# Will this change to a Trainium2 kernel pass its check?

The kernel runs 3 model parts in a row (pe, gru, lumina) on the 8 cores of one Trainium2 chip. It is written with Tile and Bass and kept as a source tree under src/, which a build step joins into one file. The check builds it, runs it in the instruction-level simulator with the race detector on, and compares the outputs with a reference. The source before the change passes.

## The change

~~~diff
--- a/src/common/arena.py
+++ b/src/common/arena.py
@@ -12,8 +12,6 @@
         self.used = used
     def __getitem__(self, name):
         self.used.add(name)
-        return super().__getitem__(name)
-    def read(self, name):
         return super().__getitem__(name)
 class Arena:
     def __init__(self, nc):
--- a/src/gru/load.py
+++ b/src/gru/load.py
@@ -26,5 +26,5 @@
         k["gb_ol"].append(stream.load(sp, t["gb_ol"][32 * g : 32 * g + 32, :], ins["gru_b_o"][at : at + c.OUT_W].partition_broadcast(32)))
     return k
 def last_rows(nc, t, stream):
-    return [stream.load(nc.sync, t["gxl"][32 * g : 32 * g + 32, :], t.read("y_g")[64:96, c.OUT_W * (g % 2) : c.OUT_W * (g % 2) + c.OUT_W]) for g in range(4)]
+    return [stream.load(nc.sync, t["gxl"][32 * g : 32 * g + 32, :], t["y_g"][64:96, c.OUT_W * (g % 2) : c.OUT_W * (g % 2) + c.OUT_W]) for g in range(4)]
 
--- a/src/gru/out.py
+++ b/src/gru/out.py
@@ -25,7 +25,8 @@
     v = nc.vector
     for ticket in tk["gb_o"] + tk["gb_ol"] + tk["gxl"]:
         stream.need(v, ticket)
-    s.rs.up(v.tensor_tensor(out=t["gyp"][:, :], in0=t.read("y_g")[0:64, 0:768], in1=t["gb_o"][:, :], op=ALU.add))
+    s.y0.wait(v, 1)
+    s.rs.up(v.tensor_tensor(out=t["gyp"][:, :], in0=t["y_g"][0:64, 0:768], in1=t["gb_o"][:, :], op=ALU.add))
     s.rs.up(v.tensor_tensor(out=t["gxl"][:, :], in0=t["gxl"][:, :], in1=t["gb_ol"][:, :], op=ALU.add))
 def add_early(nc, a, t, s):
     s.rs.wait(nc.vector, 1)
--- a/src/gru/section.py
+++ b/src/gru/section.py
@@ -8,19 +8,21 @@
 FREES = (5, 11, 17, 19)
 def section(tc, a, t, k, ins, stream, tk, every):
     nc = tc.nc
-    s = Sems(tc, "g", own="ho fin", pe="pb pt pr pz pn pe pl dn fm ht bt", act="r z n hl da kp", dve="dv h t1 t2 zh om on hm yp yl fy y st fi fo hr rs",
+    s = Sems(tc, "g", own="ho fin", pe="pb pt pr pz pn pe pl dn fm ht bt yr", act="r z n hl da kp y0", dve="y1 dv h t1 t2 zh om on hm yp yl fy y st fi fo hr rs",
              pool="rv rp")
     done = {}
     a.used.clear()
     with tc.tile_critical(name="gru", done=done):
-        tk["gxl"] = load.last_rows(nc, t, stream)
         e = iter(range(mlp.M))
         for b in range(3):
             drive.all_rows(nc, a, t, s, stream, tk, b)
         drive.first_state(nc, a, t, k, s, stream, tk)
         for b in range(3, 6):
             drive.all_rows(nc, a, t, s, stream, tk, b)
-        down_e(nc, a, t, s, e, 5)
+        s.da.wait(nc.tensor, 2)
+        s.dv.wait(nc.tensor, 3)
+        mlp.turn_back(nc, a, t, k, s)
+        down_e(nc, a, t, s, e, 3)
         for gate in (0, 2, 1):
             drive.share(nc, a, t, s, stream, tk, 0, gate)
         for step in range(c.STEPS):
@@ -39,18 +41,10 @@
             recur.turn_state(nc, a, t, k, s, step, "on")
             down_e(nc, a, t, s, e, 2 if step + 1 < c.STEPS else 0)
         out.last(nc, a, t, s)
-        tk |= {"lw_o": [], "lw_gu": []}
-        for part in range(3):
-            s.dn.wait(nc.sync, part + 1)
-            tk["lw_o"] += l_load.w_o(nc, t, ins, stream, part)
-            if part < 2:
-                s.hm.wait(nc.sync, 2 * part + 3)
-                tk["lw_gu"].append(l_load.gate_up(nc, t, ins, stream, part))
-        s.dn.wait(nc.sync, 4)
-        tk |= l_load.rows(nc, t, every, stream)
         recur.store_rest(nc, a, t, s, 0)
         for b in (1, 3, 5):
             drive.store_all(nc, a, t, s, b)
+        mlp.store_rows(nc, a, t, s, 0)
         for step in range(c.STEPS):
             if step:
                 recur.keep(nc, t, s, step)
@@ -62,6 +56,19 @@
         recur.store_main(nc, a, t, s, 0)
         for b in (0, 2, 4):
             drive.store_all(nc, a, t, s, b)
+        mlp.store_rows(nc, a, t, s, 1)
+        s.y0.wait(nc.sync, 1)
+        s.y1.wait(nc.sync, 1)
+        tk["gxl"] = load.last_rows(nc, t, stream)
+        tk |= {"lw_o": [], "lw_gu": []}
+        for part in range(3):
+            s.dn.wait(nc.sync, part + 1)
+            tk["lw_o"] += l_load.w_o(nc, t, ins, stream, part)
+            if part < 2:
+                s.hm.wait(nc.sync, 2 * part + 3)
+                tk["lw_gu"].append(l_load.gate_up(nc, t, ins, stream, part))
+        s.dn.wait(nc.sync, 4)
+        tk |= l_load.rows(nc, t, every, stream)
         for step in range(c.STEPS):
             recur.products(nc, a, t, s, step)
             recur.store_main(nc, a, t, s, step + 1)
--- a/src/pe/front.py
+++ b/src/pe/front.py
@@ -7,19 +7,19 @@
 def names(op, *numbers):
     return " ".join(f"{op}{n}" for n in numbers)
 LAST = attention.PER * len(attention.BLOCKS)
-PE = """H14 T0 H8 T1 H5 c0 H3 T2 B K0 c1 T3 Q0 c2 T4 x0 V0 c3 T5 c4 T6 K1 c5 T7 T8 y0 K2 T9 x1 V1 k0 q0
+PE = """H6 A H8 T0 H8 T1 H5 c0 H3 T2 B K0 c1 T3 Q0 c2 T4 x0 V0 c3 T5 c4 T6 K1 c5 T7 T8 y0 K2 T9 x1 V1 k0 q0
         K3 x2 V2a x3 V2b k1 k2 s0 Q1a V3a s1 s2 w0 Q1b k3 s3 w1 V3b y1 q1 s4 w2 V4 w3 s5 w4 s6 w5 Q2a s7 s8 w6 Q2b
         s9 w7 y2 s10 w8 q2 s11 w9
         """ + " ".join(f"s{n + 2} w{n}" for n in range(10, LAST - 2)) + f" w{LAST - 2} w{LAST - 1}"
 ACT = "T0 T1 c0 W T2 B K0 c1 T3 Q0 c2 T4 V0 c3 T5 c4 T6 K1 c5 T7 T8 K2 T9 V1 K3 V2 e0 e1 e2 Q1 e3 V3 e4 V4 e5 e6 e7 Q2 " + names("e", *range(8, LAST))
-DVE = """S0 G0 N0 S1 G1 S2 N1 G2 A W N2 S3 G3 S4 N3 G4 S5 x0 N4 G5 S6 X0 N5 G6 S7 N6 G7 S8 N7 G8 S9 N8 G9 y0 x1 N9
+DVE = """S0 G0 A N0 S1 G1 S2 N1 G2 W N2 S3 G3 S4 N3 G4 S5 x0 N4 G5 S6 X0 N5 G6 S7 N6 G7 S8 N7 G8 S9 N8 G9 y0 x1 N9
          Y0 X1 x2 k0 x3 X2 q0 X3 Z0 k1 k2 k3 y1 q1 Y1 Z1 d0 y2 Y2 Z2 q2 d1 d2 d3 d4"""
 POOL = "R0 R1 D0 R2 D1 R3 D2 R4 D3 R5 D4 R6 D5 R7 R8 R9"
 TURNS = Turns(pe=PE, act=ACT, dve=DVE)
 UNIT = {"K": 0, "Q": 1, "k": 0, "q": 1, "x": 0, "y": 1, "X": 0, "Y": 1}
 def section(tc, a, t, k, ins, stream):
     nc, tk = tc.nc, {}
-    s = Sems(tc, "pf", own="ws fg fin", pe="bm tr ct pj rt nr pv st2 po fl qt", act="be ht cs qb vv ex ln qs",
+    s = Sems(tc, "pf", own="ws fg fin", pe="gt bm tr ct pj rt nr pv st2 po fl qt", act="be ht cs qb vv ex ln qs",
              dve="vec st ag hr t1 qc ro sq nk kb bd cl fm rc nd", pool="ve rs cd bz")
     def pe(order):
         for op, i, part in steps(order):
@@ -30,6 +30,8 @@
                 ln_a.transpose(nc, a, t, k, s, i)
             elif op == "B":
                 ln_a.biases(nc, a, t, s, stream, tk)
+            elif op == "A":
+                ln_a.turn_vectors(nc, a, t, s, stream, tk)
             elif op == "H":
                 warm(nc, a, t, i, 7)
             elif op in "xy":
@@ -70,7 +72,7 @@
             elif op == "N":
                 ln_a.normalize(nc, t, s, i)
             elif op == "A":
-                ln_a.gain(nc, t, s, stream, tk)
+                ln_a.gain(nc, a, t, s)
             elif op == "W":
                 ln_a.scale_weights(nc, t, s, stream, tk, nc.vector, range(4, 8))
             elif op in "xy":
@@ -95,11 +97,11 @@
     with tc.tile_critical(name="pe_front", done=done):
         tk.update(l_load.cond(nc, t, ins, stream))
         tk.update(load.first(nc, t, ins, stream))
-        load.tables(nc, t, ins, stream, tk, nc.gpsimd, 0)
+        for j in range(2):
+            load.tables(nc, t, ins, stream, tk, nc.gpsimd, j)
         pe("H6 M")
         mod.silu(nc, a, t, s)
         nc.scalar.preload_act_table_set("natural_log_exp_and_others")
-        load.tables(nc, t, ins, stream, tk, nc.scalar, 1)
         tk.update(load.second(nc, t, s, ins, stream, tk))
         tk.update(l_load.modulation(nc, t, ins, stream))
         s.bz.up(nc.gpsimd.memset(t["bvrow"][:, :], 0.0))
--- a/src/pe/ln_a.py
+++ b/src/pe/ln_a.py
@@ -3,14 +3,22 @@
 from src.pe import config as c
 AF = mybir.ActivationFunctionType
 ALU = mybir.AluOpType
-def gain(nc, t, s, stream, tk):
-    stream.need(nc.vector, tk["gb"][0])
-    s.vec.up(nc.vector.tensor_copy(t["gain"][:, :], t["gb_a"][:, 0, :]))
+def turn_vectors(nc, a, t, s, stream, tk):
+    for j, ticket in enumerate(tk["gb"]):
+        stream.need(nc.tensor, ticket)
+        for ch in range(c.K):
+            last = nc.tensor.matmul(a.bank(5, 1, at=8 * j + ch), lhsT=t["gb_row"][:, j, ch :: c.K], rhs=t["ones"][0:1, 0:1], start=True, stop=True, skip_group_check=True)
+    s.gt.up(last)
+def gain(nc, a, t, s):
+    s.gt.wait(nc.vector, 1)
+    nc.vector.tensor_copy(t["gain"][:, :], a.bank(5, 8))
+    s.vec.up(nc.vector.tensor_copy(t["gb_a"][:, :], a.bank(5, 8, at=8)))
 def biases(nc, a, t, s, stream, tk):
     pe = nc.tensor
-    for ticket in [tk["gb"][1]] + tk["w"] + tk["b"]:
+    for ticket in tk["w"] + tk["b"]:
         stream.need(pe, ticket)
-    b_a, one = t["gb_a"][:, 1, :], t["ones"][0:1, 0:1]
+    s.vec.wait(pe, 1)
+    b_a, one = t["gb_a"], t["ones"][0:1, 0:1]
     for m in range(2):
         for ch in range(c.K):
             pe.matmul(a.bank(6, 1, at=m), lhsT=t["wraw"][:, m, ch, :], rhs=b_a[:, ch : ch + 1], start=ch == 0, stop=False)
--- a/src/pe/load.py
+++ b/src/pe/load.py
@@ -11,7 +11,7 @@
         k["x", i] = stream.load(sp, t["x"][:, i, :], x[:, i, :])
         for m, name in weights.get(i, ()):
             k["w"].append(stream.load(sp, t["wraw"][:, m, :, :], ins[name].rearrange("(p j) n -> p j n", j=8)))
-    k["gb"] = [stream.load(act, t["gb_a"][:, j, :], ins[name].rearrange("(p j) -> p j", j=8)) for j, name in enumerate(("pe_g_a", "pe_b_a"))]
+    k["gb"] = [stream.load(act, t["gb_row"][:, j, :], ins[name][:].partition_broadcast(1)) for j, name in enumerate(("pe_g_a", "pe_b_a"))]
     k["b"] = [stream.load(act, t["braw"][:, j, :], ins[name][:].partition_broadcast(1)) for j, name in enumerate(("pe_b_q", "pe_b_k", "pe_b_v"))]
     return k
 def own_rows(nc, t, ins):
--- a/src/pe/mlp.py
+++ b/src/pe/mlp.py
@@ -35,16 +35,20 @@
     s.dn.wait(nc.vector, i + 1)
     s.xm.wait(nc.vector, 2)
     s.yt.up(nc.vector.scalar_tensor_tensor(t["gxT"][:, ch, :], g_part(a, i), t["vec"][:, 48 + ch : 49 + ch], t["xT"][:, ch, :], ALU.mult, ALU.add))
-def turn_back(nc, a, t, k, s, which):
-    s.ge.wait(nc.tensor, M)
-    for i in which:
-        ch = CHUNKS[i]
-        s.yt.wait(nc.tensor, i + 1)
-        last = nc.tensor.transpose(a.bank_bf(4, 128, rows=slice(0, 96), at=128 * ch), t["gxT"][:, ch, :], k.ident)
-    s.yr.up(last)
-def store_rows(nc, a, t, s):
-    s.yr.wait(nc.scalar, s.yr.count())
-    s.y.up(nc.scalar.copy(t["y_g"][:, :], a.bank_bf(4, 1024, rows=slice(0, 96))))
+ROW_BANKS = (5, 7)
+def turn_back(nc, a, t, k, s):
+    for ch in range(8):
+        last = nc.tensor.transpose(a.bank_bf(ROW_BANKS[ch // 4], 128, rows=slice(0, 96), at=128 * (ch % 4)), t["gxT"][:, ch, :], k.ident)
+        if ch % 4 == 3:
+            s.yr.up(last)
+def store_rows(nc, a, t, s, half):
+    eng = nc.vector if half else nc.scalar
+    s.yr.wait(eng, half + 1)
+    out, ps = t["y_g"][:, 512 * half : 512 * half + 512], a.bank_bf(ROW_BANKS[half], 512, rows=slice(0, 96))
+    if half:
+        s.y1.up(eng.tensor_copy(out, ps))
+    else:
+        s.y0.up(eng.copy(out, ps))
 def down_e(nc, a, t, i):
     for n in range(2):
         last = nc.tensor.matmul(a.bank(6, rows=slice(64 * n, 64 * n + 64)), lhsT=t["hid"][:, i, 96:160], rhs=t["w_down"][:, i, 512 * n : 512 * n + 512], start=i == 0, stop=False, skip_group_check=True)
--- a/src/pe/mlp_section.py
+++ b/src/pe/mlp_section.py
@@ -6,7 +6,7 @@
 from src.pe import ln_m, mlp
 def section(tc, a, t, k, ins, stream, tk, every):
     nc = tc.nc
-    s = Sems(tc, "pm", own="ge yt y fin", pe="mt gt lt lp up dn yr", pool="ld", dve="mc lf lw lc se gm xm lq ls lb lf2")
+    s = Sems(tc, "pm", own="ge yt fin", pe="mt gt lt lp up dn", pool="ld", dve="mc lf lw lc se gm xm lq ls lb lf2")
     done = {}
     a.used.clear()
     with tc.tile_critical(name="pe_mlp", done=done):
@@ -31,10 +31,8 @@
         s.lc.wait(nc.tensor, 1)
         for i in range(8):
             mlp.down_g(nc, a, t, s, stream, tk, i)
-        mlp.turn_back(nc, a, t, k, s, range(8))
         for m in range(mlp.M):
             mlp.gelu(nc, a, t, s, m)
-        mlp.store_rows(nc, a, t, s)
         tables.duplicate(nc, t, s, stream, tk)
         s.gm.up(nc.vector.memset(t["gh0"][:, :], 0.0))
         ln_m.residual(nc, a, t, s)
@@ -47,5 +45,5 @@
         for i in range(8):
             fold.projections(nc, t, s, stream, tk, range(3 * i, 3 * i + 3) if i < 2 else range(i + 4, i + 5))
             mlp.finish_g(nc, a, t, s, i)
-        close(nc, a, s, done, "dve act pe pool", [(s.ge, ["hid"]), (s.yt, ["gxT", 0, 1]), (s.y, ["y_g", 2])], [every])
+        close(nc, a, s, done, "dve act pe pool", [(s.ge, ["hid", 2]), (s.yt, ["gxT", 0, 1])], [every])
 
--- a/src/pe/out.py
+++ b/src/pe/out.py
@@ -2,14 +2,11 @@
 from src.pe import config as c
 def buffers(nc):
     return nc.dram_tensor("y0_g", [c.ROWS - c.FIRST, c.D], BF), nc.dram_tensor("y0_e", [c.FIRST, c.D], BF)
-def sends_g(t, buf):
-    place = lambda rank: buf[:, :].rearrange("(t r i) f -> r t i f", t=6, r=8)[rank]
-    return [(place, t["y_g"][:, :])]
-def sends_e(t, buf):
-    place = lambda rank: buf[:, :].rearrange("(r m) (n f) -> r n m f", r=8, n=2)[rank]
-    return [(place, t["y_e"][:, :])]
-def store_g(nc, bufs, out, here):
-    return nc.sync.dma_start(out=out[c.FIRST :, :], in_=bufs[0][:, :], cond=here)
-def store_e(nc, bufs, out, here):
-    return nc.sync.dma_start(out=out[0 : c.FIRST, :], in_=bufs[1][:, :], cond=here)
+def sends(t, bufs):
+    g = lambda rank: bufs[0][:, :].rearrange("(t r i) f -> r t i f", t=6, r=8)[rank]
+    e = lambda rank: bufs[1][:, :].rearrange("(r m) (n f) -> r n m f", r=8, n=2)[rank]
+    return [(g, t["y_g"][:, :]), (e, t["y_e"][:, :])]
+def store(nc, bufs, out, here):
+    return (nc.sync.dma_start(out=out[c.FIRST :, :], in_=bufs[0][:, :], cond=here),
+            nc.sync.dma_start(out=out[0 : c.FIRST, :], in_=bufs[1][:, :], cond=here))
 
--- a/src/pe/plan.py
+++ b/src/pe/plan.py
@@ -16,7 +16,8 @@
     "vec": ("D", 3136, (128, 64), F32),
     "lbd": ("D", 3776, (128, 8), F32),
     "gain": ("D", 3328, (128, 8), F32),
-    "gb_a": ("D", 3424, (128, 2, 8), BF),
+    "gb_a": ("D", 3424, (128, 8), BF),
+    "gb_row": ("D", 39936, (1, 2, 1024), BF),
     "mv": ("D", 3456, (128, 16, 2), F32),
     "rs": ("D", 3584, (128, 16), F32),
     "beff": ("D", 3648, (128, 4), F32),
--- a/src/schedule.py
+++ b/src/schedule.py
@@ -44,23 +44,22 @@
     mlp_section.section(tc, a, t, k, ins, stream, tk, every)
     tc.no_sync_barrier()
     y0, y1 = pe_out.buffers(nc), gru_out.buffer(nc)
-    to_first(tc, pe_out.sends_g(t, y0[0]), [y0[0][:, :]], "y0")
-    tc.no_sync_barrier()
     def before_norm():
         tc.no_sync_barrier()
         gru_section.section(tc, a, t, k, ins, stream, tk, every)
     arrived = exchange.gather(tc, t["hn_all"][:, :, :, :], t["hn_own"][:, :, :], "R p q i -> S p R q i", hold=True, body=before_norm)
-    order.behind(tc, pe_out.store_g(nc, y0, outs[0], pid == 0), arrived, "as below")
     tc.no_sync_barrier()
-    to_first(tc, pe_out.sends_e(t, y0[1]) + gru_out.sends(t, y1), [y0[1][:, :], y1[:, :]], "y1")
+    to_first(tc, pe_out.sends(t, y0), [x[:, :] for x in y0], "y0")
     flag = l_true_max.load_flag(nc, t)
     def before_heads():
         sections.attend(tc, a, t, k, ins, stream, tk)
         l_true_max.again(tc, a, t, k, flag)
     exchange.scatter(tc, [(t["lrecv"][:, :, :, :], t["lsend"][:, :, :, :])], "R p S n i -> S p R n i", before_heads)
+    to_first(tc, gru_out.sends(t, y1), [y1[:, :]], "y1")
+    tc.no_sync_barrier()
     sections.project(tc, a, t, k, ins, stream, tk)
     arrived = exchange.gather(tc, t["lh2_all"][:, :, :, :], t["lh2_own"][:, :, :], "R p q i -> S p R q i")
-    for store in (pe_out.store_e(nc, y0, outs[0], pid == 0), nc.sync.dma_start(out=outs[1][:, :], in_=y1[:, :], cond=pid == 0)):
+    for store in (*pe_out.store(nc, y0, outs[0], pid == 0), nc.sync.dma_start(out=outs[1][:, :], in_=y1[:, :], cond=pid == 0)):
         order.behind(tc, store, arrived, "output stores run beside the layers' work, not beside the exchanges")
     sums = lambda u, body: exchange.scatter(tc, [(t[f"lpr{u}"][:, :], t[f"lps{u}"][:, :])], "R (S i) f -> S (R i) f", body)
     here = pid == 0, pid_act == 0
~~~

## Review

How does src/gru/section.py order its instructions, and where does the moved last_rows line stand?

~~~text
$ cat -n src/gru/section.py | sed -n '1,80p'
1	from src.common.sems import Sems, close
2	from src.common.warm import warm
3	from src.gru import config as c
4	from src.gru import drive, load, out, recur
5	from src.lumina import fold, ln
6	from src.lumina import load as l_load
7	from src.pe import mlp
8	FREES = (5, 11, 17, 19)
9	def section(tc, a, t, k, ins, stream, tk, every):
10	    nc = tc.nc
11	    s = Sems(tc, "g", own="ho fin", pe="pb pt pr pz pn pe pl dn fm ht bt", act="r z n hl da kp", dve="dv h t1 t2 zh om on hm yp yl fy y st fi fo hr rs",
12	             pool="rv rp")
13	    done = {}
14	    a.used.clear()
15	    with tc.tile_critical(name="gru", done=done):
16	        tk["gxl"] = load.last_rows(nc, t, stream)
17	        e = iter(range(mlp.M))
18	        for b in range(3):
19	            drive.all_rows(nc, a, t, s, stream, tk, b)
20	        drive.first_state(nc, a, t, k, s, stream, tk)
21	        for b in range(3, 6):
22	            drive.all_rows(nc, a, t, s, stream, tk, b)
23	        down_e(nc, a, t, s, e, 5)
24	        for gate in (0, 2, 1):
25	            drive.share(nc, a, t, s, stream, tk, 0, gate)
26	        for step in range(c.STEPS):
27	            for gate in (0, 2, 1):
28	                recur.state_share(nc, a, t, s, stream, tk, step, gate)
29	            if step + 1 < c.STEPS:
30	                drive.share(nc, a, t, s, stream, tk, step + 1, 0)
31	                down_e(nc, a, t, s, e, 1)
32	                drive.share(nc, a, t, s, stream, tk, step + 1, 2)
33	                warm(nc, a, t, 1)
34	            else:
35	                out.early(nc, a, t, s, stream, tk)
36	            recur.turn_state(nc, a, t, k, s, step, "zh")
37	            if step + 1 < c.STEPS:
38	                drive.share(nc, a, t, s, stream, tk, step + 1, 1)
39	            recur.turn_state(nc, a, t, k, s, step, "on")
40	            down_e(nc, a, t, s, e, 2 if step + 1 < c.STEPS else 0)
41	        out.last(nc, a, t, s)
42	        tk |= {"lw_o": [], "lw_gu": []}
43	        for part in range(3):
44	            s.dn.wait(nc.sync, part + 1)
45	            tk["lw_o"] += l_load.w_o(nc, t, ins, stream, part)
46	            if part < 2:
47	                s.hm.wait(nc.sync, 2 * part + 3)
48	                tk["lw_gu"].append(l_load.gate_up(nc, t, ins, stream, part))
49	        s.dn.wait(nc.sync, 4)
50	        tk |= l_load.rows(nc, t, every, stream)
51	        recur.store_rest(nc, a, t, s, 0)
52	        for b in (1, 3, 5):
53	            drive.store_all(nc, a, t, s, b)
54	        for step in range(c.STEPS):
55	            if step:
56	                recur.keep(nc, t, s, step)
57	            recur.gates(nc, a, t, s, step)
58	            recur.store_rest(nc, a, t, s, step + 1)
59	        for ticket in tk["gh0"]:
60	            stream.need(nc.vector, ticket)
61	        s.h.up(nc.vector.tensor_copy(t["gh"][:, :], t["gh0"][:, :]))
62	        recur.store_main(nc, a, t, s, 0)
63	        for b in (0, 2, 4):
64	            drive.store_all(nc, a, t, s, b)
65	        for step in range(c.STEPS):
66	            recur.products(nc, a, t, s, step)
67	            recur.store_main(nc, a, t, s, step + 1)
68	            if step == 3:
69	                out.residuals(nc, t, s, stream, tk)
70	        out.add_last(nc, a, t, s)
71	        s.yl.wait(nc.vector, 1)
72	        ln.stats(nc, t, s, t["gyl"][:, :])
73	        out.add_early(nc, a, t, s)
74	        down_e(nc, a, t, s, e, 5)
75	        ln.mix(nc, a, t, k, s, 2)
76	        ln.unmix(nc, a, t, s, 2)
77	        ln.rstd(nc, t, k, s)
78	        ln.normalize_first(nc, t, s)
79	        down_e(nc, a, t, s, e, 5)
80	        ln.transpose(nc, a, t, k, s, t["lh1"], 2, 3)
~~~

Lines 9 to 80 show the order: last_rows stood first at line 16. How does src/gru/drive.py use banks and the semaphores da and dv, since the new turn_back waits on da 2 and dv 3 before writing banks 5 and 7?

~~~text
$ cat -n src/gru/drive.py | sed -n '1,80p'
1	from src.gru import config as c
2	R, Z, N = 0, 1, 2
3	BLOCK, BANKS = 384, (0, 1, 2, 5, 7, 3)
4	def rows(g):
5	    return slice(32 * g, 32 * g + 32)
6	def selectors(nc, t, k, s):
7	    s.se.up(nc.vector.memset(t["gsel"][:, :, :], 0.0))
8	    s.se.wait(nc.vector, 1)
9	    nc.vector.memset(t["gsel"][96:97, :, :], 1.0)
10	    s.se.up(nc.vector.tensor_copy(t["gsel"][0:96, :, 0:16], k.ident[0:96, 0:96].rearrange("p (t i) -> p t i", t=c.STEPS)))
11	def all_rows(nc, a, t, s, stream, tk, b):
12	    pe = nc.tensor
13	    if b == 0:
14	        for ticket in tk["w_in"]:
15	            stream.need(pe, ticket)
16	    if b == 5:
17	        s.hm.wait(pe, 1)
18	    at = BLOCK * b
19	    out = a.bank(BANKS[b], BLOCK, rows=slice(0, 96))
20	    for q in range(c.K):
21	        last = pe.matmul(out, lhsT=t["gxT"][:, q, :], rhs=t["w_in"][:, q, at : at + BLOCK], start=q == 0, stop=q == c.K - 1)
22	    s.pb.up(last)
23	def driven(t, at, w):
24	    return t["gdrz"][:, at : at + w] if at < 1536 else t["gdn"][:, at - 1536 : at - 1536 + w]
25	def store_all(nc, a, t, s, b):
26	    src, out = a.bank(BANKS[b], BLOCK, rows=slice(0, 96)), driven(t, BLOCK * b, BLOCK)[0:96]
27	    if b % 2:
28	        s.pb.wait(nc.scalar, b + 1)
29	        s.da.up(nc.scalar.copy(out, src))
30	    else:
31	        s.pb.wait(nc.vector, b + 1)
32	        s.dv.up(nc.vector.tensor_copy(out, src))
33	def share(nc, a, t, s, stream, tk, step, gate):
34	    pe = nc.tensor
35	    for ticket in tk["gb"]:
36	        stream.need(pe, ticket)
37	    (s.r, s.z, s.t2)[gate].wait(pe, step)
38	    s.dv.wait(pe, gate + 1)
39	    s.da.wait(pe, gate + 1)
40	    for g in range(c.FOLD):
41	        pe.matmul(a.bank(gate, c.W, rows(g)), lhsT=t["gsel"][:, step, :], rhs=driven(t, c.D * gate + c.W * g, c.W), start=True, stop=gate == 2, skip_group_check=True)
42	def first_state(nc, a, t, k, s, stream, tk):
43	    for ticket in tk["gh0"]:
44	        stream.need(nc.tensor, ticket)
45	    s.h.wait(nc.tensor, 1)
46	    s.pt.up(turn(nc, a, t["gh0"], k, True, True))
47	def turn(nc, a, part, k, start, stop):
48	    nc.tensor.matmul(a.bank(3, 128), lhsT=part[:, 0:128], rhs=k.ident, start=start, stop=stop, skip_group_check=True)
49	    for half in range(2):
50	        last = nc.tensor.matmul(a.bank(4, 128, rows=slice(64 * half, 64 * half + 64)), lhsT=part[:, 128:192], rhs=k.ident, start=start, stop=stop, skip_group_check=True)
51	    return last
~~~

Lines 3, 25 to 32 of drive.py show that blocks 3 and 4 fill banks 5 and 7, emptied by da 2 and dv 3 if no other increments exist. The hazards are reuse of banks 5 and 7 while y_g is copied, and the gxl ticket order. Which banks does src/gru/recur.py take?

~~~text
$ cat -n src/gru/recur.py | sed -n '1,80p'
1	from concourse import mybir
2	from src.gru import config as c
3	from src.gru.drive import N, R, Z, rows, turn
4	AF = mybir.ActivationFunctionType
5	ALU = mybir.AluOpType
6	def state_share(nc, a, t, s, stream, tk, step, gate):
7	    pe = nc.tensor
8	    if step == 0 and gate == 0:
9	        for ticket in tk["w_back"]:
10	            stream.need(pe, ticket)
11	    if gate == 0:
12	        s.hm.wait(pe, step + 1)
13	        s.hl.wait(pe, 2 * step + 2)
14	    at = c.D * gate
15	    for q in range(c.K):
16	        for g in range(c.FOLD):
17	            out = a.bank(gate, c.W, rows(g), at=c.W if gate == 2 else 0)
18	            last = pe.matmul(out, lhsT=t["ghT"][:, step, q, :], rhs=t["w_back"][:, q, at + c.W * g : at + c.W * g + c.W],
19	                             start=gate == 2 and q == 0, stop=q == c.K - 1, skip_group_check=True)
20	    (s.pr, s.pz, s.pn)[gate].up(last)
21	def gates(nc, a, t, s, step):
22	    s.pr.wait(nc.scalar, step + 1)
23	    s.t1.wait(nc.scalar, step)
24	    s.r.up(nc.scalar.activation(t["gr"][:, :], a.bank(R, c.W), AF.Sigmoid))
25	    s.pz.wait(nc.scalar, step + 1)
26	    s.om.wait(nc.scalar, step)
27	    s.z.up(nc.scalar.activation(t["gz"][:, :], a.bank(Z, c.W), AF.Sigmoid))
28	    s.t2.wait(nc.scalar, step + 1)
29	    s.on.wait(nc.scalar, step)
30	    s.n.up(nc.scalar.activation(t["gn"][:, :], t["gt"][:, :], AF.Tanh))
31	def products(nc, a, t, s, step):
32	    v = nc.vector
33	    s.r.wait(v, step + 1)
34	    s.pn.wait(v, step + 1)
35	    s.n.wait(v, step)
36	    s.t1.up(v.tensor_tensor(out=t["gt"][:, :], in0=a.bank(N, c.W, at=c.W), in1=t["gr"][:, :], op=ALU.mult))
37	    s.t1.wait(v, step + 1)
38	    s.t2.up(v.tensor_tensor(out=t["gt"][:, :], in0=a.bank(N, c.W), in1=t["gt"][:, :], op=ALU.add))
39	    s.z.wait(v, step + 1)
40	    s.h.wait(v, step + 1)
41	    s.pt.wait(v, step + 1)
42	    s.zh.up(v.tensor_tensor(out=t["gzh"][:, :], in0=t["gz"][:, :], in1=t["gh"][:, :], op=ALU.mult))
43	    s.om.up(v.tensor_scalar(t["gom"][:, :], t["gz"][:, :], -1.0, 1.0, ALU.mult, ALU.add))
44	    s.n.wait(v, step + 1)
45	    s.om.wait(v, step + 1)
46	    s.on.up(v.tensor_tensor(out=t["gon"][:, :], in0=t["gom"][:, :], in1=t["gn"][:, :], op=ALU.mult))
47	def turn_state(nc, a, t, k, s, step, which):
48	    if which == "zh":
49	        s.zh.wait(nc.tensor, step + 1)
50	        turn(nc, a, t["gzh"], k, True, False)
51	    else:
52	        s.on.wait(nc.tensor, step + 1)
53	        s.pt.up(turn(nc, a, t["gon"], k, False, True))
54	def cut(x):
55	    return x.rearrange("p (g i) -> p g i", g=c.FOLD)
56	def store_main(nc, a, t, s, n):
57	    s.pt.wait(nc.vector, n + 1)
58	    if n < c.STEPS:
59	        s.hm.up(nc.vector.tensor_copy(t["ghT"][:, n, 0:4, :], cut(a.bank(3, 128))))
60	        if n:
61	            s.on.wait(nc.vector, n)
62	            s.h.up(nc.vector.tensor_tensor(out=t["gh"][:, :], in0=t["gzh"][:, :], in1=t["gon"][:, :], op=ALU.add))
63	    else:
64	        s.hm.up(nc.vector.tensor_copy(t["glast"][:, 0:4, 16:32], cut(a.bank(3, 128))[:, :, 0:16]))
65	def store_rest(nc, a, t, s, n):
66	    s.pt.wait(nc.scalar, n + 1)
67	    for half in range(2):
68	        p = slice(64 * half, 64 * half + 64)
69	        src = cut(a.bank(4, 128, rows=p))[:, half::2, :]
70	        if n < c.STEPS:
71	            s.hl.up(nc.scalar.copy(t["ghT"][p, n, 4:6, :], src))
72	        else:
73	            s.hl.up(nc.scalar.copy(t["glast"][p, 4:6, 16:32], src[:, :, 0:16]))
74	def keep(nc, t, s, n):
75	    s.hm.wait(nc.scalar, n + 1)
76	    s.hl.wait(nc.scalar, 2 * n + 2)
77	    src = t["ghT"][:, n, :, 0:16]
78	    out = t["gtr"][:, :, 16 * n - 16 : 16 * n] if n < 5 else t["glast"][:, :, 0:16]
79	    s.kp.up(nc.scalar.copy(out, src))
~~~

drive.py alone does not show who writes banks 5 and 7 after the new transposes. Which banks do out.early, out.last and the additions in src/gru/out.py take, and what do they wait for?

~~~text
$ cat -n src/gru/out.py | sed -n '1,60p'
1	from concourse import mybir
2	from src.common.arena import BF
3	from src.gru import config as c
4	ALU = mybir.AluOpType
5	HALVES = ((0, 512, 5), (512, 256, 7))
6	def early(nc, a, t, s, stream, tk):
7	    s.kp.wait(nc.tensor, 4)
8	    for ticket in tk["gw_o"]:
9	        stream.need(nc.tensor, ticket)
10	    for at, w, bank in HALVES:
11	        for q in range(c.K):
12	            last = nc.tensor.matmul(a.bank(bank, w, rows=slice(0, 64)), lhsT=t["gtr"][:, q, :], rhs=t["gw_o"][:, q, at : at + w], start=q == 0, stop=q == c.K - 1)
13	        s.pe.up(last)
14	def last(nc, a, t, s):
15	    s.kp.wait(nc.tensor, 5)
16	    s.hm.wait(nc.tensor, c.STEPS + 1)
17	    s.hl.wait(nc.tensor, 2 * c.STEPS + 2)
18	    s.r.wait(nc.tensor, c.STEPS)
19	    for q in range(c.K):
20	        for g in range(4):
21	            at = c.OUT_W * (g % 2)
22	            last = nc.tensor.matmul(a.bank(0, c.OUT_W, rows=slice(32 * g, 32 * g + 32)), lhsT=t["glast"][:, q, :], rhs=t["gw_o"][:, q, at : at + c.OUT_W], start=q == 0, stop=q == c.K - 1, skip_group_check=True)
23	    s.pl.up(last)
24	def residuals(nc, t, s, stream, tk):
25	    v = nc.vector
26	    for ticket in tk["gb_o"] + tk["gb_ol"] + tk["gxl"]:
27	        stream.need(v, ticket)
28	    s.rs.up(v.tensor_tensor(out=t["gyp"][:, :], in0=t.read("y_g")[0:64, 0:768], in1=t["gb_o"][:, :], op=ALU.add))
29	    s.rs.up(v.tensor_tensor(out=t["gxl"][:, :], in0=t["gxl"][:, :], in1=t["gb_ol"][:, :], op=ALU.add))
30	def add_early(nc, a, t, s):
31	    s.rs.wait(nc.vector, 1)
32	    for i, (at, w, bank) in enumerate(HALVES):
33	        s.pe.wait(nc.vector, i + 1)
34	        s.yp.up(nc.vector.tensor_tensor(out=t["gyp"][:, at : at + w], in0=a.bank(bank, w, rows=slice(0, 64)), in1=t["gyp"][:, at : at + w], op=ALU.add))
35	def add_last(nc, a, t, s):
36	    s.pl.wait(nc.vector, 1)
37	    s.rs.wait(nc.vector, 2)
38	    s.yl.up(nc.vector.tensor_tensor(out=t["gyl"][:, :], in0=a.bank(0, c.OUT_W), in1=t["gxl"][:, :], op=ALU.add))
39	def buffer(nc):
40	    return nc.dram_tensor("y1_all", [c.STEPS * 128, c.D], BF)
41	def sends(t, buf):
42	    rows = buf[:, :].rearrange("(t r i) f -> r t i f", t=c.STEPS, r=8)
43	    out = [(lambda rank: rows[rank, 0:4], t["gyp"][:, :])]
44	    for g in range(2):
45	        cols = slice(c.OUT_W * g, c.OUT_W * g + c.OUT_W)
46	        out.append((lambda rank, cols=cols: rows[rank, 4:6, :, cols], t["gyl"][32 * g : 32 * g + 32, :]))
47	    return out
~~~

Where does src/pe/plan.py place gain, gb_a and the neighbours of gb_row, and with what sizes?

~~~text
$ cat -n src/pe/plan.py | sed -n '1,70p'
1	from src.common.arena import BF, F32, I32
2	PLAN = {
3	    "x": ("A", 0, (128, 10, 1024), BF),
4	    "hT": ("A", 20480, (128, 8, 1280), BF),
5	    "wraw": ("A", 40960, (128, 3, 8, 128), BF),
6	    "wqkv": ("A", 47104, (128, 3, 8, 128), BF),
7	    "hrow0": ("A", 53248, (128, 1024), BF),
8	    "hrow1": ("A", 55296, (128, 1024), BF),
9	    "hrow2": ("D", 30720, (128, 1024), BF),
10	    "qk0": ("A", 57344, (128, 2, 1280), BF),
11	    "csrow": ("A", 62464, (128, 2, 10, 32), BF),
12	    "w_down": ("A", 0, (128, 32, 1024), BF),
13	    "w_up0": ("B", 0, (128, 8, 2048), BF),
14	    "w_up1": ("B", 32768, (128, 8, 2048), BF),
15	    "w_o": ("C", 0, (128, 8, 1024), BF),
16	    "vec": ("D", 3136, (128, 64), F32),
17	    "lbd": ("D", 3776, (128, 8), F32),
18	    "gain": ("D", 3328, (128, 8), F32),
19	    "gb_a": ("D", 3424, (128, 2, 8), BF),
20	    "mv": ("D", 3456, (128, 16, 2), F32),
21	    "rs": ("D", 3584, (128, 16), F32),
22	    "beff": ("D", 3648, (128, 4), F32),
23	    "raw": ("D", 3680, (128, 2, 12), F32),
24	    "ksm": ("D", 3360, (128, 16), F32),
25	    "fm": ("D", 3808, (128, 8), F32),
26	    "flag": ("D", 3840, (1, 1), I32),
27	    "fmx": ("D", 2912, (128, 2, 3), F32),
28	    "cosT": ("D", 4096, (128, 1280), BF),
29	    "sinT": ("D", 6656, (128, 1280), BF),
30	    "Q": ("D", 9216, (128, 1280), BF),
31	    "K": ("D", 11776, (128, 1280), BF),
32	    "csdup": ("D", 19456, (128, 2, 10, 128), BF),
33	    "V": ("D", 14336, (128, 10, 192), BF),
34	    "bvrow": ("D", 18176, (128, 128), BF),
35	    "braw": ("D", 28672, (1, 3, 128), BF),
36	    "sq0": ("D", 25600, (128, 512), BF),
37	    "sq1": ("D", 26624, (128, 512), BF),
38	    "rope_tmp": ("D", 32768, (128, 2, 512), BF),
39	    "PT": ("D", 19456, (128, 3, 1024), BF),
40	    "nmx": ("D", 27648, (128, 10, 2), BF),
41	    "nmT": ("D", 28160, (128, 256), BF),
42	    "rc": ("D", 30720, (128, 2, 256), F32),
43	    "cl": ("D", 61440, (128, 2, 256), F32),
44	    "send": ("D", 34816, (128, 8, 160), BF),
45	    "recv": ("D", 37376, (128, 8, 160), BF),
46	    "xo_g": ("D", 39936, (96, 1024), BF),
47	    "xo_e": ("D", 41984, (128, 512), BF),
48	    "ls_a": ("D", 43008, (128, 1024), BF),
49	    "b_down": ("D", 46848, (1, 1024), BF),
50	    "b_o": ("D", 49152, (1, 1024), BF),
51	    "ls_m": ("D", 53248, (1, 1024), BF),
52	    "xb_g": ("D", 55296, (96, 1024), F32),
53	    "xb_e": ("D", 59392, (128, 512), F32),
54	    "h2T": ("D", 61440, (128, 8, 160), BF),
55	    "ones": ("D", 64000, (128, 128), BF),
56	    "vrow": ("D", 64256, (64, 128), BF),
57	    "hid": ("D", 4096, (128, 32, 160), BF),
58	    "lb_o": ("D", 19456, (1, 1024), BF),
59	    "xT": ("D", 19456, (128, 8, 96), F32),
60	    "tmp_e": ("D", 16640, (128, 512), F32),
61	    "h2_g": ("D", 25600, (96, 1024), BF),
62	    "h2_e": ("D", 27648, (128, 512), BF),
63	    "y_g": ("D", 28672, (96, 1024), BF),
64	    "y_e": ("D", 30720, (128, 512), BF),
65	}
~~~

The diff puts gb_row in D from 39936, where xo_g starts too, and the bank 5 and 7 readers precede out.early through kp and hm. Which engine orders surround the new step A in src/pe/front.py?

~~~text
$ cat -n src/pe/front.py | sed -n '1,80p'
1	from src.common.sems import Sems, close
2	from src.common.turns import Turns, steps
3	from src.common.warm import warm
4	from src.lumina import load as l_load
5	from src.lumina import mod
6	from src.pe import attention, attention_true_max, ln_a, load, proj, qkv
7	def names(op, *numbers):
8	    return " ".join(f"{op}{n}" for n in numbers)
9	LAST = attention.PER * len(attention.BLOCKS)
10	PE = """H14 T0 H8 T1 H5 c0 H3 T2 B K0 c1 T3 Q0 c2 T4 x0 V0 c3 T5 c4 T6 K1 c5 T7 T8 y0 K2 T9 x1 V1 k0 q0
11	        K3 x2 V2a x3 V2b k1 k2 s0 Q1a V3a s1 s2 w0 Q1b k3 s3 w1 V3b y1 q1 s4 w2 V4 w3 s5 w4 s6 w5 Q2a s7 s8 w6 Q2b
12	        s9 w7 y2 s10 w8 q2 s11 w9
13	        """ + " ".join(f"s{n + 2} w{n}" for n in range(10, LAST - 2)) + f" w{LAST - 2} w{LAST - 1}"
14	ACT = "T0 T1 c0 W T2 B K0 c1 T3 Q0 c2 T4 V0 c3 T5 c4 T6 K1 c5 T7 T8 K2 T9 V1 K3 V2 e0 e1 e2 Q1 e3 V3 e4 V4 e5 e6 e7 Q2 " + names("e", *range(8, LAST))
15	DVE = """S0 G0 N0 S1 G1 S2 N1 G2 A W N2 S3 G3 S4 N3 G4 S5 x0 N4 G5 S6 X0 N5 G6 S7 N6 G7 S8 N7 G8 S9 N8 G9 y0 x1 N9
16	         Y0 X1 x2 k0 x3 X2 q0 X3 Z0 k1 k2 k3 y1 q1 Y1 Z1 d0 y2 Y2 Z2 q2 d1 d2 d3 d4"""
17	POOL = "R0 R1 D0 R2 D1 R3 D2 R4 D3 R5 D4 R6 D5 R7 R8 R9"
18	TURNS = Turns(pe=PE, act=ACT, dve=DVE)
19	UNIT = {"K": 0, "Q": 1, "k": 0, "q": 1, "x": 0, "y": 1, "X": 0, "Y": 1}
20	def section(tc, a, t, k, ins, stream):
21	    nc, tk = tc.nc, {}
22	    s = Sems(tc, "pf", own="ws fg fin", pe="bm tr ct pj rt nr pv st2 po fl qt", act="be ht cs qb vv ex ln qs",
23	             dve="vec st ag hr t1 qc ro sq nk kb bd cl fm rc nd", pool="ve rs cd bz")
24	    def pe(order):
25	        for op, i, part in steps(order):
26	            m = 2 * i + UNIT.get(op, 0)
27	            if op == "M":
28	                mod.turn_cond(nc, a, t, k, s, stream, tk)
29	            elif op == "T":
30	                ln_a.transpose(nc, a, t, k, s, i)
31	            elif op == "B":
32	                ln_a.biases(nc, a, t, s, stream, tk)
33	            elif op == "H":
34	                warm(nc, a, t, i, 7)
35	            elif op in "xy":
36	                qkv.norms(nc, a, t, k, s, TURNS, m)
37	            elif op == "c":
38	                qkv.table_block(nc, a, t, k, s, i)
39	            elif op == "V":
40	                qkv.values(nc, a, t, s, i, part)
41	            elif op in "KQ":
42	                qkv.project(nc, a, t, s, TURNS, m, part)
43	            elif op in "sw":
44	                (attention.scores if op == "s" else attention.weigh)(nc, a, t, s, TURNS, i)
45	            else:
46	                qkv.rotate(nc, a, t, k, s, TURNS, m)
47	    def act(order):
48	        for op, i, _ in steps(order):
49	            if op == "W":
50	                ln_a.scale_weights(nc, t, s, stream, tk, nc.scalar, range(4))
51	            elif op == "T":
52	                ln_a.evacuate(nc, a, t, s, i)
53	            elif op == "B":
54	                ln_a.store_biases(nc, a, t, s)
55	            elif op == "c":
56	                qkv.store_block(nc, a, t, s, i)
57	            elif op == "V":
58	                qkv.store_values(nc, a, t, s, i)
59	            elif op == "e":
60	                attention.exponentials(nc, a, t, s, i)
61	            else:
62	                qkv.add_bias(nc, a, t, s, TURNS, 2 * i + UNIT[op])
63	    def dve(order):
64	        for op, i, _ in steps(order):
65	            m = 2 * i + UNIT.get(op, 0)
66	            if op == "S":
67	                ln_a.stats(nc, t, s, stream, tk, i)
68	            elif op == "G":
69	                ln_a.aggregate(nc, t, s, i)
70	            elif op == "N":
71	                ln_a.normalize(nc, t, s, i)
72	            elif op == "A":
73	                ln_a.gain(nc, t, s, stream, tk)
74	            elif op == "W":
75	                ln_a.scale_weights(nc, t, s, stream, tk, nc.vector, range(4, 8))
76	            elif op in "xy":
77	                qkv.square(nc, t, s, TURNS, m)
78	            elif op in "XY":
79	                qkv.maximum(nc, a, t, s, TURNS, m)
80	            elif op == "Z":
~~~

What does the section do from line 80 on, and where do the loads stand?

~~~text
$ cat -n src/pe/front.py | sed -n '80,140p'
80	            elif op == "Z":
81	                qkv.bound(nc, t, s, TURNS, i)
82	            elif op == "d":
83	                attention.divide(nc, a, t, k, s, i)
84	            else:
85	                qkv.combine(nc, a, t, s, TURNS, m)
86	    def pool(order):
87	        for op, i, _ in steps(order):
88	            if op == "R":
89	                ln_a.rstd(nc, t, k, s, i)
90	            else:
91	                qkv.duplicate(nc, t, s, stream, tk, i)
92	    done = {}
93	    a.used.clear()
94	    attention_true_max.expect_to_skip(tc)
95	    with tc.tile_critical(name="pe_front", done=done):
96	        tk.update(l_load.cond(nc, t, ins, stream))
97	        tk.update(load.first(nc, t, ins, stream))
98	        load.tables(nc, t, ins, stream, tk, nc.gpsimd, 0)
99	        pe("H6 M")
100	        mod.silu(nc, a, t, s)
101	        nc.scalar.preload_act_table_set("natural_log_exp_and_others")
102	        load.tables(nc, t, ins, stream, tk, nc.scalar, 1)
103	        tk.update(load.second(nc, t, s, ins, stream, tk))
104	        tk.update(l_load.modulation(nc, t, ins, stream))
105	        s.bz.up(nc.gpsimd.memset(t["bvrow"][:, :], 0.0))
106	        pool(POOL)
107	        pe(PE)
108	        act(ACT)
109	        dve(DVE)
110	        attention.report(nc, a, t, s)
111	        s.pv.wait(nc.sync, 5)
112	        s.pj.wait(nc.sync, 7)
113	        tk["w_mod"].append(l_load.w_mod(nc, t, ins, stream, 2))
114	        s.ro.wait(nc.sync, 7)
115	        tk["w_down"] = load.down(nc, t, ins, stream, range(6, 8))
116	        close(nc, a, s, done, "dve act pe pool", [(s.fg, ["flag", "send"])])
117	    return tk
~~~

Which queue and which order bring in xo_g, xo_e, ls_a and gb_row in src/pe/load.py?

~~~text
$ cat -n src/pe/load.py | sed -n '1,70p'
1	from concourse import bass
2	from src.common import rope
3	from src.pe import config as c
4	VECS = (("pe_g_m", 0, 8), ("pe_b_m", 8, 8), ("pe_b_up", 16, 32), ("pe_ls_m", 48, 8), ("pe_b_down", 56, 8))
5	def first(nc, t, ins, stream):
6	    k = {"w": [], "cs": []}
7	    sp, act = nc.sync, nc.scalar
8	    x = ins["pe_x"].rearrange("(n p) d -> p n d", p=128)
9	    weights = {2: ((1, "pe_w_k"), (0, "pe_w_q")), 3: ((2, "pe_w_v"),)}
10	    for i in range(c.TILES):
11	        k["x", i] = stream.load(sp, t["x"][:, i, :], x[:, i, :])
12	        for m, name in weights.get(i, ()):
13	            k["w"].append(stream.load(sp, t["wraw"][:, m, :, :], ins[name].rearrange("(p j) n -> p j n", j=8)))
14	    k["gb"] = [stream.load(act, t["gb_a"][:, j, :], ins[name].rearrange("(p j) -> p j", j=8)) for j, name in enumerate(("pe_g_a", "pe_b_a"))]
15	    k["b"] = [stream.load(act, t["braw"][:, j, :], ins[name][:].partition_broadcast(1)) for j, name in enumerate(("pe_b_q", "pe_b_k", "pe_b_v"))]
16	    return k
17	def own_rows(nc, t, ins):
18	    pid = nc.gpsimd.partition_id()
19	    g = ins["pe_x"][c.FIRST :, :].rearrange("(t s) d -> t s d", t=c.STEPS)
20	    for s in range(c.STEPS):
21	        nc.gpsimd.dma_start(out=t["xo_g"][16 * s : 16 * s + 16, :], in_=g[s, bass.ds(pid * 16, 16), :])
22	    for n in range(2):
23	        nc.gpsimd.dma_start(out=t["xo_e"][64 * n : 64 * n + 64, :], in_=ins["pe_x"][bass.ds(pid * 64, 64), 512 * n : 512 * n + 512])
24	def tables(nc, t, ins, stream, tk, queue, j):
25	    tk["cs"] += rope.load(stream, queue, ins[("pe_cos", "pe_sin")[j]], t["csrow"], j, ((0, 4), (512, 4), (1024, 2)))
26	def second(nc, t, s, ins, stream, tk):
27	    k = {}
28	    for ticket in tk["w"] + tk["cs"] + tk["gb"] + tk["b"]:
29	        stream.need(nc.sync, ticket)
30	    k["vec"] = [stream.load(nc.sync, t["vrow"][row : row + n, :], ins[name].rearrange("(c p) -> c p", p=128)) for name, row, n in VECS]
31	    k["ls_a"] = stream.load(nc.sync, t["ls_a"][:, :], ins["pe_ls_a"][:].partition_broadcast(128))
32	    w_o, w_up = (ins[n].rearrange("(c p) n -> p c n", p=128) for n in ("pe_w_o", "pe_w_up"))
33	    k["w_o"] = [stream.load(nc.sync, t["w_o"][:, 4 * m : 4 * m + 4, :], w_o[:, 4 * m : 4 * m + 4, :]) for m in range(2)]
34	    for half in range(2):
35	        k["w_up", half] = [stream.load(nc.sync, t[f"w_up{half}"][:, 2 * m : 2 * m + 2, :], w_up[:, 2 * m : 2 * m + 2, 2048 * half : 2048 * half + 2048]) for m in range(4)]
36	    k["row"] = {x: stream.load(nc.sync, t[x][:, :], ins[f"pe_{x}"][:].partition_broadcast(1)) for x in ("b_o", "ls_m", "b_down")}
37	    s.hr.wait(nc.sync, c.TILES)
38	    return k
39	def down(nc, t, ins, stream, parts):
40	    w = ins["pe_w_down"].rearrange("(c p) n -> p c n", p=128)
41	    return [stream.load(nc.sync, t["w_down"][:, 4 * m : 4 * m + 4, :], w[:, 4 * m : 4 * m + 4, :]) for m in parts]
~~~

load.py lines 28 to 31 show ls_a, D 43008 to 45056, loaded on sync after tickets only, while gb_row, D 39936 to 44032, is read by PE: a suspected overwrite. Does src/common/stream.py add any wait that would order PE before that load?

~~~text
$ cat -n src/common/stream.py | sed -n '1,60p'
1	DEPTH = 12
2	class Stream:
3	    def __init__(self, tc):
4	        self.tc = tc
5	        self.rings = {}
6	        self.seen = {}
7	    def load(self, queue, out, in_):
8	        key = str(queue.engine)
9	        if key not in self.rings:
10	            self.rings[key] = [0, [self.tc.alloc_semaphore(f"load_{key.split('.')[-1]}_{i}") for i in range(DEPTH)]]
11	        ring = self.rings[key]
12	        turn, sem = ring[0] // DEPTH, ring[1][ring[0] % DEPTH]
13	        if turn:
14	            queue.wait_ge(sem, 16 * turn)
15	        queue.dma_start(out=out, in_=in_).then_inc(sem, 16)
16	        ring[0] += 1
17	        return sem, 16 * (turn + 1)
18	    def need(self, engine, ticket):
19	        sem, value = ticket
20	        key = (str(engine.engine), sem.num)
21	        if value > self.seen.get(key, 0):
22	            engine.wait_ge(sem, value)
23	            self.seen[key] = value
~~~

stream.py lines 12 to 15 add only a wait on older loads of the same queue, so no PE wait precedes ls_a there. The plan lines give the overlap of gb_row and ls_a in partition 0 as D 43008 to 44032. Which banks do the front's own qkv steps use, compared with bank 5 columns 0 to 15 for the new vectors?

~~~text
$ grep -rnE 'a\.bank(_bf)?\(|def |\.wait\(nc\.tensor|\.wait\(pe' src/pe/qkv.py
13:def unit(m):
16:def group(name, row):
18:def count(turns, engine, ops, m):
20:def duplicate(nc, t, s, stream, tk, x):
26:def block(x):
28:def table_block(nc, a, t, k, s, x):
30:    s.cd.wait(nc.tensor, x + 1)
31:    s.cs.wait(nc.tensor, x - 1)
33:        last = nc.tensor.transpose(a.bank_bf(4 + x % 2, 128, at=128 * n), t["csdup"][:, j, tile + n, :], k.ident)
35:def store_block(nc, a, t, s, x):
39:    s.cs.up(nc.scalar.copy(out, a.bank_bf(4 + x % 2, 128 * w).rearrange("q (n p) -> q p n", n=w)))
40:def freed(nc, s, turns, by):
43:        (s.nk if ops == "XY" else s.t1).wait(nc.tensor, count(turns, "dve", ops, m))
44:def project(nc, a, t, s, turns, m, part=""):
46:    s.ws.wait(nc.tensor, 8)
47:    s.ht.wait(nc.tensor, (at + n) // 128)
49:    s.vv.wait(nc.tensor, 5 if m == 5 else 0)
51:        last = nc.tensor.matmul(a.bank(BANK[m], n), lhsT=t["wqkv"][:, col, ch, :], rhs=t["hT"][:, ch, at : at + n], start=ch == 0, stop=ch == c.K - 1, skip_group_check=True)
54:def add_bias(nc, a, t, s, turns, m):
58:    s.qb.up(nc.scalar.activation(t["qk0"][:, col, at : at + n], a.bank(BANK[m], n), AF.Identity, bias=t["beff"][:, col : col + 1]))
59:def rotate(nc, a, t, k, s, turns, m):
61:    s.qb.wait(nc.tensor, count(turns, "act", "KQ", m))
62:    s.cs.wait(nc.tensor, 6)
64:    s.rt.up(nc.tensor.matmul(a.bank(TURN_BANK[m], n), lhsT=k.rot, rhs=t["qk0"][:, col, at : at + n], start=True, stop=True, skip_group_check=True))
65:def combine(nc, a, t, s, turns, m):
72:    s.t1.up(nc.vector.tensor_tensor(out=tmp, in0=a.bank(TURN_BANK[m], n), in1=t["sinT"][:, cols], op=ALU.mult))
78:def square(nc, t, s, turns, m):
85:def norms(nc, a, t, k, s, turns, m):
87:    s.sq.wait(nc.tensor, count(turns, "dve", "xy", m))
88:    s.nr.up(nc.tensor.matmul(a.bank(BANK[m], n), lhsT=k.head_mean, rhs=t[f"sq{m % 2}"][:, 0:n], start=True, stop=True, skip_group_check=True))
89:def maximum(nc, a, t, s, turns, m):
92:    s.nk.up(nc.vector.tensor_reduce(out=t["ksm"][:, at : at + 1], in_=a.bank(BANK[m], n), axis=AX.X, op=ALU.max))
93:def bound(nc, t, s, turns, u):
107:def values(nc, a, t, s, v, part=""):
108:    s.ws.wait(nc.tensor, 8)
109:    s.ht.wait(nc.tensor, 2 * v + 2)
110:    s.be.wait(nc.tensor, 1)
111:    s.vv.wait(nc.tensor, v)
113:        ps = a.bank(V_BANK, 128, at=128 * i)
119:def store_values(nc, a, t, s, v):
(41 lines in all)
~~~

Bank 5's next writer in the front, table_block of step c1, follows B with its vec wait. The bank of the warm function matters for the front and for gru line 33. Which bank does src/common/warm.py write, and does it wait for anything?

~~~text
$ grep -rnE . src/common/warm.py
1:def warm(nc, a, t, n, bank=7, times=4):
2:    ones = t["ones"][:, :].unsqueeze(1).broadcast_to([128, times, 128])
3:    for _ in range(n):
4:        nc.tensor.matmul(a.bank(bank, 128 * times).rearrange("p (n c) -> p n c", n=times), lhsT=t["ones"][:, :], rhs=ones, start=True, stop=True)
~~~

warm.py line 1 defaults to bank 7, and its first gru use follows a t2 wait. The remaining question is whether the unordered gb_row read and ls_a load make the check report a race.

## Verdict

1. The change loads two pe_front vectors into gb_row, has PE turn them into bank 5, and moves the y_g transposes, copies and sends into or behind gru.
2. gb_row: plan.py puts it at D 39936, 2 x 1024 x 2 = 4096 bytes, so to 44032. ls_a starts at D 43008 (line 48). Partition 0 is shared from 43008 to 44032, inside the second vector. Before, gb_a lay at 3424, clear of ls_a.
3. turn_vectors reads gb_row on PE. load.second sends ls_a on sync (load.py line 31) after tickets w, cs, gb and b; these prove only loads complete. stream.py lines 13 and 14 add a wait on older sync loads. No wait on gt or vec stands there, so the PE read and the DMA write are unordered. This hazard weighs most and likely fires as a data race.
4. Bank 5 in the front: table_block c1 follows B, which waits for vec 1. This hazard is closed.
5. Banks 5 and 7 in gru: da 2 and dv 3 free them; early waits for kp 4, behind hm 5 and both copies; warm follows share's t2 wait. This hazard is closed.
6. gxl: last_rows precedes the dn waits on sync, so residuals is not blocked. This hazard is closed.

Forecast: data race.

## The check

~~~text
tile_stack_pe_gru_lumina.py: 50 modules, 2257 lines
E   concourse.bass_interp.WorkerRaceCondition: Worker process crashed during simulation: 1 (exit code 1), 2 (exit code 1), 3 (exit code 1), 4 (exit code 1), 5 (exit code 1), 6 (exit code 1), 7 (exit code 1), 8 (exit code 1)
E   Worker 1 raised bass_rust.RaceCondition: Single-core race (core 0)
E   WRITE(timed_kernel/ls_a_152) without proper synchronization with prior op READ(timed_kernel/gb_row_123) which is PE instruction #22, but this WRITE is only synchronized with PE instructions through #0. The current op is SDMA packets on HWDGE queue of SP (qSPDynamicHW) engines 0,1,2,3,4,5,6,7,8,9,10,11,12,13,14,15 (#18 on engine 0).
E   Prior Instruction I-466 :  PE Matmult wait:S[load_Activation_2]>=16 out=[dt.float32@banks45_set+520:[[1024, 128], [1, 1]]] in=[dt.bfloat16@timed_kernel/ones_159_set:[[128, 1], [1, 1]], dt.bfloat16@timed_kernel/gb_row_123_set+1024:[[2048, 1], [8, 128]]] start_tensor_calc=True stop_tensor_calc=True tile_size=(32, 128) tile_position=(0, 0)  layer=timed_kernel
E   Current Instruction I-353 :  SP DMACopy wait:S[load_SP_6]>=16 out=[dt.bfloat16@timed_kernel/ls_a_152_set:[[1024, 128], [1, 1024]]] in=[dt.bfloat16@pe_ls_a_set:[[0, 128], [1, 1024]]] queue=qSPDynamicHW mode=Copy oob_is_err=True cce_op=AluOpType.bypass single_packet=False ant_dge_precooked=True  update:S[load_SP_6]+=16 layer=timed_kernel
E   Prior READ AP: PhysicalAccessPattern(ap=[[2048, 1], [8, 128]], offset=1024, dtype=dt.bfloat16, dynamic_ap_info=None, memref='timed_kernel/gb_row_123', memsetref='timed_kernel/gb_row_123_set', shape_register=None, bass_ap=None)
E   Current WRITE AP: PhysicalAccessPattern(ap=[[1024, 128], [1, 1024]], offset=0, dtype=dt.bfloat16, dynamic_ap_info=None, memref='timed_kernel/ls_a_152', memsetref='timed_kernel/ls_a_152_set', shape_register=None, bass_ap=None)
E   Shadow view of prior READ:89
E   Shadow view of current WRITE:152
E   Prior Instruction Traceback:
E     File "test_sim_stack_pe_gru_lumina.py", line 1161, in test_tile_stack_pe_gru_lumina
E       _rtest()
E     File "test_sim_stack_pe_gru_lumina.py", line 867, in test_tile_stack_pe_gru_lumina
E       _ret = tile_stack_pe_gru_lumina_kernel(tc, ins, outs)
E     File "src/main.py:8, in tile_stack_pe_gru_lumina_kernel
E       schedule__run(tc, ins, outs)
E     File "src/schedule.py:41, in schedule__run
E       tk, (pid, pid_act) = common_exchange__scatter(tc, [(t["recv"][:, :, :], t["send"][:, :, :])], body=before_mix)
E     File "src/common/exchange.py:6, in common_exchange__scatter
E       made = body()
E     File "src/schedule.py:34, in before_mix
E       tk = pe_front__section(tc, a, t, k, ins, stream)
E     File "src/pe/front.py:109, in pe_front__section
E       pe(pe_front__PE)
E     File "src/pe/front.py:34, in pe
E       pe_ln_a__turn_vectors(nc, a, t, s, stream, tk)
E     File "src/pe/ln_a.py:10, in pe_ln_a__turn_vectors
E       last = nc.tensor.matmul(a.bank(5, 1, at=8 * j + ch), lhsT=t["gb_row"][:, j, ch :: pe_config__K], rhs=t["ones"][0:1, 0:1], start=True, stop=True, skip_group_check=True)
E   Current Instruction Traceback:
E     File "test_sim_stack_pe_gru_lumina.py", line 1161, in test_tile_stack_pe_gru_lumina
E       _rtest()
E     File "test_sim_stack_pe_gru_lumina.py", line 867, in test_tile_stack_pe_gru_lumina
E       _ret = tile_stack_pe_gru_lumina_kernel(tc, ins, outs)
E     File "src/main.py:8, in tile_stack_pe_gru_lumina_kernel
E       schedule__run(tc, ins, outs)
E     File "src/schedule.py:41, in schedule__run
E       tk, (pid, pid_act) = common_exchange__scatter(tc, [(t["recv"][:, :, :], t["send"][:, :, :])], body=before_mix)
E     File "src/common/exchange.py:6, in common_exchange__scatter
E       made = body()
E     File "src/schedule.py:34, in before_mix
...
E     File "src/common/stream.py:15, in load
E       queue.dma_start(out=out, in_=in_).then_inc(sem, 16)
E   caused by RuntimeError: in instruction I-353: OpDebugInfo(OpDebugInfoData { op_name: None, tensorizer_id: None, filename: Some("tile_stack_pe_gru_lumina.py"), lineno: Some(209), bass_funcname: Some("common_stream__Stream.load"), kernel_name: Some("test_tile_stack_pe_gru_lumina:timed_kernel"), 
E   (The other workers' errors are in this exception's `raised`, and on stderr.)
1 failed
~~~

## Finding the cause

The ls_a load I-353 overwrites bytes of gb_row that PE matmul I-466 reads, with PE known only through instruction 0. Moving gb_row to D 30720 would put it on hrow2, rope_tmp and rc: which lines of src touch those tiles?

~~~text
$ grep -rnE 'hrow|rope_tmp|"rc"|lwqkv"|y_e"|gb_row' src
src/pe/mlp.py:67:    s.y.up(v.tensor_tensor(out=t["y_e"][:, :], in0=t["xb_e"][:, :], in1=t["tmp_e"][:, :], op=ALU.add))
src/pe/attention_true_max.py:47:        rc = t["rc"][head(h), 0, :]
src/pe/plan.py:7:    "hrow0": ("A", 53248, (128, 1024), BF),
src/pe/plan.py:8:    "hrow1": ("A", 55296, (128, 1024), BF),
src/pe/plan.py:9:    "hrow2": ("D", 30720, (128, 1024), BF),
src/pe/plan.py:20:    "gb_row": ("D", 39936, (1, 2, 1024), BF),
src/pe/plan.py:39:    "rope_tmp": ("D", 32768, (128, 2, 512), BF),
src/pe/plan.py:43:    "rc": ("D", 30720, (128, 2, 256), F32),
src/pe/plan.py:65:    "y_e": ("D", 30720, (128, 512), BF),
src/pe/ln_a.py:10:            last = nc.tensor.matmul(a.bank(5, 1, at=8 * j + ch), lhsT=t["gb_row"][:, j, ch :: c.K], rhs=t["ones"][0:1, 0:1], start=True, stop=True, skip_group_check=True)
src/pe/ln_a.py:59:    s.hr.up(norm.normalize(nc, t[f"hrow{i % 3}"][:, :], t["x"][:, i, :], t["mv"][:, i, 0:1], t["rs"][:, i : i + 1]))
src/pe/ln_a.py:63:    ps, h = a.bank_bf(i % 2), t[f"hrow{i % 3}"]
src/pe/attention.py:61:    cl, rc = t["cl"][:, b % 2, :], t["rc"][:, b % 2, :]
src/pe/load.py:14:    k["gb"] = [stream.load(act, t["gb_row"][:, j, :], ins[name][:].partition_broadcast(1)) for j, name in enumerate(("pe_g_a", "pe_b_a"))]
src/pe/qkv.py:68:    q, tmp = t["qk0"][:, col, cols], t["rope_tmp"][:, turn % 2, 0:n]
src/pe/out.py:8:    return [(g, t["y_g"][:, :]), (e, t["y_e"][:, :])]
src/lumina/plan.py:27:    "lwqkv": ("D", 31744, (128, 6, 576), BF),
src/lumina/fold.py:30:        q, out = step % c.K1, t["lwqkv"][:, step % c.K1, :]
src/lumina/qkv.py:12:            last = nc.tensor.matmul(out, lhsT=t["lwqkv"][:, q, at : at + m], rhs=t["hn_all"][:, :, q, :], start=q == 0, stop=q == c.K1 - 1)
src/lumina/qkv.py:18:        nc.tensor.matmul(ps, lhsT=t["hn2"][:, q, 128 * u : 128 * u + 128], rhs=t["lwqkv"][:, q, 384:576], start=q == 0, stop=False)
~~~

Which engine writes rope_tmp in src/pe/qkv.py, and what precedes those writes?

~~~text
$ cat -n src/pe/qkv.py | sed -n '1,80p'
1	from concourse import mybir
2	from src.common import rope
3	from src.pe import config as c
4	AF = mybir.ActivationFunctionType
5	ALU = mybir.AluOpType
6	AX = mybir.AxisListType
7	OPS = ("KQ", "kq", "xy", "XY")
8	BANK = (2, 3, 2, 3, 7, 6, 2)
9	TURN_BANK = (4, 5, 4, 7, 7, 6, 7)
10	BEFORE = {2: ("XY", 0), 3: ("XY", 1), 6: ("XY", 2)}
11	TURN_BEFORE = {2: ("kq", 0), 4: ("XY", 4), 6: ("kq", 4), 3: ("kq", 6), 5: ("XY", 5)}
12	V_BANK = 6
13	def unit(m):
14	    name = "Q" if m % 2 else "K"
15	    return (0 if m % 2 else 1), *c.GROUPS[name][m // 2], name
16	def group(name, row):
17	    return 2 * max(g for g, (at, _) in enumerate(c.GROUPS[name]) if at <= row) + (name == "Q")
18	def count(turns, engine, ops, m):
19	    return turns(engine, ops, ops[m % 2], m // 2)
20	def duplicate(nc, t, s, stream, tk, x):
21	    stream.need(nc.gpsimd, tk["cs"][x])
22	    j, _, w, tile = block(x)
23	    for h in range(2):
24	        last = rope.duplicate(nc, t["csrow"], t["csdup"], slice(tile, tile + w), j, h)
25	    s.cd.up(last)
26	def block(x):
27	    return x // 3, *((0, 4, 0), (512, 4, 4), (1024, 2, 8))[x % 3]
28	def table_block(nc, a, t, k, s, x):
29	    j, at, w, tile = block(x)
30	    s.cd.wait(nc.tensor, x + 1)
31	    s.cs.wait(nc.tensor, x - 1)
32	    for n in range(w):
33	        last = nc.tensor.transpose(a.bank_bf(4 + x % 2, 128, at=128 * n), t["csdup"][:, j, tile + n, :], k.ident)
34	    s.ct.up(last)
35	def store_block(nc, a, t, s, x):
36	    j, at, w, _ = block(x)
37	    s.ct.wait(nc.scalar, x + 1)
38	    out = t[("cosT", "sinT")[j]][:, at : at + 128 * w].rearrange("q (p n) -> q p n", n=w)
39	    s.cs.up(nc.scalar.copy(out, a.bank_bf(4 + x % 2, 128 * w).rearrange("q (n p) -> q p n", n=w)))
40	def freed(nc, s, turns, by):
41	    if by:
42	        ops, m = by
43	        (s.nk if ops == "XY" else s.t1).wait(nc.tensor, count(turns, "dve", ops, m))
44	def project(nc, a, t, s, turns, m, part=""):
45	    col, at, n, _ = unit(m)
46	    s.ws.wait(nc.tensor, 8)
47	    s.ht.wait(nc.tensor, (at + n) // 128)
48	    freed(nc, s, turns, BEFORE.get(m))
49	    s.vv.wait(nc.tensor, 5 if m == 5 else 0)
50	    for ch in range(4 if part == "b" else 0, 4 if part == "a" else c.K):
51	        last = nc.tensor.matmul(a.bank(BANK[m], n), lhsT=t["wqkv"][:, col, ch, :], rhs=t["hT"][:, ch, at : at + n], start=ch == 0, stop=ch == c.K - 1, skip_group_check=True)
52	    if part != "a":
53	        s.pj.up(last)
54	def add_bias(nc, a, t, s, turns, m):
55	    col, at, n, _ = unit(m)
56	    s.be.wait(nc.scalar, 1)
57	    s.pj.wait(nc.scalar, count(turns, "pe", "KQ", m))
58	    s.qb.up(nc.scalar.activation(t["qk0"][:, col, at : at + n], a.bank(BANK[m], n), AF.Identity, bias=t["beff"][:, col : col + 1]))
59	def rotate(nc, a, t, k, s, turns, m):
60	    col, at, n, _ = unit(m)
61	    s.qb.wait(nc.tensor, count(turns, "act", "KQ", m))
62	    s.cs.wait(nc.tensor, 6)
63	    freed(nc, s, turns, TURN_BEFORE.get(m))
64	    s.rt.up(nc.tensor.matmul(a.bank(TURN_BANK[m], n), lhsT=k.rot, rhs=t["qk0"][:, col, at : at + n], start=True, stop=True, skip_group_check=True))
65	def combine(nc, a, t, s, turns, m):
66	    col, at, n, name = unit(m)
67	    cols, turn = slice(at, at + n), count(turns, "dve", "kq", m)
68	    q, tmp = t["qk0"][:, col, cols], t["rope_tmp"][:, turn % 2, 0:n]
69	    s.cs.wait(nc.vector, 6)
70	    s.ro.wait(nc.vector, turn - 2)
71	    s.rt.wait(nc.vector, count(turns, "pe", "kq", m))
72	    s.t1.up(nc.vector.tensor_tensor(out=tmp, in0=a.bank(TURN_BANK[m], n), in1=t["sinT"][:, cols], op=ALU.mult))
73	    s.qc.up(nc.vector.tensor_tensor(out=q, in0=q, in1=t["cosT"][:, cols], op=ALU.mult))
74	    s.qc.wait(nc.vector, turn)
75	    s.ro.up(nc.vector.tensor_tensor(out=t[name][:, cols], in0=q, in1=tmp, op=ALU.add))
76	MARGIN = 1 + 1 / 64
77	K_ALL, Q_UNITS, OTHER, BIAS, LARGER = 4, 5, 8, 11, 14
78	def square(nc, t, s, turns, m):
79	    col, at, n, _ = unit(m)
80	    q = t["qk0"][:, col, at : at + n]
~~~

The engine of the row normalisation matters, because hrow2 would share bytes with gb_row after a move. Which engine does normalize in src/common/norm.py use?

~~~text
$ grep -rnE . src/common/norm.py
1:from concourse import mybir
2:ALU = mybir.AluOpType
3:def fold_in(nc, mv):
4:    return nc.vector.scalar_tensor_tensor(mv[:, 1:2], mv[:, 0:1], mv[:, 0:1], mv[:, 1:2], ALU.mult, ALU.add)
5:def fold_mix(nc, ps, mix, mv):
6:    return nc.tensor.matmul(ps, lhsT=mix, rhs=mv, start=True, stop=True)
7:def fold_out(nc, mv):
8:    return nc.vector.scalar_tensor_tensor(mv[:, 1:2], mv[:, 0:1], mv[:, 0:1], mv[:, 1:2], ALU.mult, ALU.subtract)
9:def rstd(nc, var, out, mhalf, eps, sem, sign=1.0):
10:    if sign == 1.0:
11:        first = nc.gpsimd.tensor_scalar(out, var, eps, None, ALU.add)
12:    else:
13:        first = nc.gpsimd.tensor_scalar(out, var, sign, eps, ALU.mult, ALU.add)
14:    sem.wait(nc.gpsimd, sem.up(first))
15:    return nc.gpsimd.tensor_tensor(out=out, in0=out, in1=mhalf, op=ALU.pow)
16:def normalize(nc, out, x, mean, r):
17:    return nc.vector.tensor_scalar(out, x, mean, r, ALU.subtract, ALU.mult)
~~~

Does any other tile lie in region D in bytes 30720 to 34816?

~~~text
$ grep -rnE 'alloc_sbuf|a\.place|\("D", (2[6-9]|3[0-9])[0-9]{3}, ' src
src/pe/plan.py:9:    "hrow2": ("D", 30720, (128, 1024), BF),
src/pe/plan.py:20:    "gb_row": ("D", 39936, (1, 2, 1024), BF),
src/pe/plan.py:36:    "braw": ("D", 28672, (1, 3, 128), BF),
src/pe/plan.py:38:    "sq1": ("D", 26624, (128, 512), BF),
src/pe/plan.py:39:    "rope_tmp": ("D", 32768, (128, 2, 512), BF),
src/pe/plan.py:41:    "nmx": ("D", 27648, (128, 10, 2), BF),
src/pe/plan.py:42:    "nmT": ("D", 28160, (128, 256), BF),
src/pe/plan.py:43:    "rc": ("D", 30720, (128, 2, 256), F32),
src/pe/plan.py:45:    "send": ("D", 34816, (128, 8, 160), BF),
src/pe/plan.py:46:    "recv": ("D", 37376, (128, 8, 160), BF),
src/pe/plan.py:47:    "xo_g": ("D", 39936, (96, 1024), BF),
src/pe/plan.py:63:    "h2_e": ("D", 27648, (128, 512), BF),
src/pe/plan.py:64:    "y_g": ("D", 28672, (96, 1024), BF),
src/pe/plan.py:65:    "y_e": ("D", 30720, (128, 512), BF),
src/gru/plan.py:6:    "gtr": ("D", 27136, (128, 6, 64), BF),
src/gru/plan.py:7:    "gb_ol": ("D", 27904, (128, 384), BF),
src/gru/plan.py:8:    "gxT": ("D", 38656, (128, 8, 96), BF),
src/schedule.py:23:    t = a.place(PE_PLAN)
src/schedule.py:24:    a.place(LUMINA_EARLY)
src/schedule.py:25:    a.place(GRU_PLAN)
src/schedule.py:26:    a.place(LUMINA_PLAN)
src/common/arena.py:20:        self.slab = nc.alloc_sbuf_tensor("arena_slab", [128, TOTAL], mybir.dt.uint8)
src/common/arena.py:33:            self.t[name] = self.nc.alloc_sbuf_tensor_at(name, list(shape), dtype, offset=self.base + start + offset)
src/common/consts.py:17:        t = arena.place(PLAN)
src/lumina/plan.py:27:    "lwqkv": ("D", 31744, (128, 6, 576), BF),
~~~

The last lines show normalize and combine writing hrow2 and rope_tmp on the vector engine, and no other front tile printed between D 30720 and 34816 apart from rc. The patch moves gb_row there; does the check then pass?

The RaceCondition names the ls_a load, DMA I-353 on SP, against the read of gb_row by PE matmul I-466 at element 1024, where the second vector starts. plan.py puts gb_row at D 39936 with 4096 bytes, to 44032, while ls_a starts at D 43008. load.py line 31 issues ls_a after load tickets alone, so SP knows of PE instruction 0 and the reader is 22. The change's plan line for gb_row set it off. At D 30720 to 34816 the sharers in the front are hrow2, rope_tmp and rc. normalize and combine write the first two on the vector engine, in steps after A, and gain waits for gt there, so the PE reads come first. rc is used by the attention division, after these.

~~~diff
--- a/src/pe/plan.py
+++ b/src/pe/plan.py
@@ -17,7 +17,7 @@
     "lbd": ("D", 3776, (128, 8), F32),
     "gain": ("D", 3328, (128, 8), F32),
     "gb_a": ("D", 3424, (128, 8), BF),
-    "gb_row": ("D", 39936, (1, 2, 1024), BF),
+    "gb_row": ("D", 30720, (1, 2, 1024), BF),
     "mv": ("D", 3456, (128, 16, 2), F32),
     "rs": ("D", 3584, (128, 16), F32),
     "beff": ("D", 3648, (128, 4), F32),
~~~

The race between gb_row and ls_a likely disappears and the kernel likely passes. If another fault remains, it likely lies in gru or behind it, in the early release of pair 2 or the later y1 send.

~~~text
tile_stack_pe_gru_lumina.py: 50 modules, 2257 lines
Relative error of output 0 in the simulator: 3.136e-03
Relative error of output 1 in the simulator: 4.564e-03
Relative error of output 2 in the simulator: 5.013e-03
1 passed
~~~

## Why

In src/pe/plan.py the change put gb_row at D 39936 with 4096 bytes, so it reached 44032, while ls_a begins at D 43008. In src/pe/load.py the ls_a load on sync stands behind waits for loads alone; no wait there is for gt, which PE raises once turn_vectors has read gb_row. The check raised RaceCondition for the ls_a write against the read of gb_row by PE instruction 22. Moving gb_row to D 30720, the patch's one edit, made the check pass. No run kept the overlap and added a wait on gt.

The overwrite that failed was ordered behind loads and not behind the PE reader; what held was gb_a or gb_row placed clear of ls_a, and, after the move, vector-engine writes of hrow2 and rope_tmp that follow gain's wait for gt.

Read before the verdict: src/gru/section.py:1-80, src/gru/drive.py:1-80, src/gru/recur.py:1-80, src/gru/out.py:1-60, src/pe/plan.py:1-70, src/pe/front.py:1-80, src/pe/front.py:80-140, src/pe/load.py:1-70, src/common/stream.py:1-60.
